# Will this change to a Trainium2 kernel pass its check?

The kernel runs 3 model parts in a row (internvit, dcn, santa) on the 8 cores of one Trainium2 chip. It is written with Tile and Bass and kept as a source tree under src/, which a build step joins into one file. The check builds it, runs it in the instruction-level simulator with the race detector on, and compares the outputs with a reference. The source before the change passes.

## The change

~~~diff
--- a/src/common/exchange.py
+++ b/src/common/exchange.py
@@ -12,8 +12,8 @@
         sem = self._sem()
         return sem, self.cc.remote_dma_broadcast_einops(out, mine, remote_sem=sem, repeat=pattern)
     def gather_shared(self, shared, out, mine):
-        self.landed(self.gather(shared[:, :, :], mine, "R p c -> S R p c"), shared[:, :, :])
-        self.tc.nc.sync.dma_start(out=out, in_=shared.rearrange("r p c -> p r c"))
+        self.landed(self.gather(shared[:, :, :], mine, "R p c -> S p R c"), shared[:, :, :])
+        self.tc.nc.sync.dma_start(out=out, in_=shared.rearrange("p r c -> p (r c)"))
     def swap(self, out, mine, pattern):
         sem = self._sem()
         return sem, self.cc.remote_dma_broadcast_einops(out, mine, remote_sem=sem, rearrange=pattern)
--- a/src/internvit/enter.py
+++ b/src/internvit/enter.py
@@ -16,14 +16,14 @@
         proj.scale_weights(col)
         proj.constants(pp[1][:, 1, :], col)
         warm(k, pp[2][:, 1, :], 12)
-        for b in range(8):
-            norm.scale(b)
-            norm.turn(b)
-            if b == 4:
-                xa = [norm.out[i] for i in range(4)]
-                f.pe.wait(proj.const, col)
-                heads = proj.heads(1, 0, pp[1][:, 0, :], xa)
-        proj.spread(1, 0, pp[1][:, 0, :], heads)
+        for b in range(9):
+            if b < 8:
+                norm.scale(b)
+            if b:
+                norm.turn(b - 1)
+        xa = [norm.out[i] for i in range(4)]
+        f.pe.wait(proj.const, col)
+        proj.spread(1, 0, pp[1][:, 0, :], proj.heads(1, 0, pp[1][:, 0, :], xa))
         xb = [norm.out[i] for i in range(4, 8)]
         proj.spread(0, 0, pp[1][:, 1, :], proj.heads(0, 0, pp[1][:, 1, :], xa))
         f.pe.wait(*proj.done[1, 0])
--- a/src/internvit/feed.py
+++ b/src/internvit/feed.py
@@ -19,10 +19,10 @@
         for i in range(4):
             ins = nc.scalar.activation(self.m.hid[:, 4 * g + i, :], self.banks[g][:, i, :], ACT.Gelu_apprx_tanh, bias=self.k.late.col(cfg.N + "b_up", 4 * g + i))
         self.out[g] = f.act.tick(ins)
-def down(k, f, m, pair, hid):
+def down(k, f, m, pair, hid, blocks=range(16)):
     nc = k.nc
     out = pair[:].rearrange("p b (m q) -> p (b m) q", m=4)
-    for j in range(16):
+    for j in blocks:
         w = k.stream.view(f"down{j // 4}")
         if hid:
             f.pe.wait(hid[j // 4])
--- a/src/internvit/ln1.py
+++ b/src/internvit/ln1.py
@@ -1,7 +1,7 @@
 import concourse.bass as bass
 from src.internvit import config as cfg
 from src.common.types import ACT, ALU, LOG_EXP, P
-DVE_COPIES = (3, 5)
+DVE_COPIES = (3, 6)
 def statistics(k, v):
     nc, ins, c = k.nc, k.ins, k.c
     with k.flows.section("vit_statistics") as f:
--- a/src/internvit/mlp.py
+++ b/src/internvit/mlp.py
@@ -1,7 +1,6 @@
 from src.internvit import config as cfg
 from src.internvit.feed import Up, down
 from src.internvit.norm2 import Half
-from src.common.pe import warm
 from src.common.types import ALU, GELU, wide
 def first(k, v, m):
     nc, pp = k.nc, k.arena.pp
@@ -30,8 +29,9 @@
         f.finish(b.varied, m.xhB, m.sqB, m.rsB, k.c.ones)
         f.finish(b.carried, m.rsB, m.cB, m.x2B, v.xb, m.db)
         f.finish(up.out[3], pp[0], pp[1])
-        share(k, f, m, "A", pp[2], down(k, f, m, pp[2], up.out), b.carried)
+        share(k, f, m, "A", pp[2], down(k, f, m, pp[2], up.out), b.carried, 0)
 def second_up(k, m, beside, fold):
+    pp = k.arena.pp
     with k.flows.section("vit_up_b") as f:
         beside(f)
         up = Up(k, f, m, "B")
@@ -39,19 +39,16 @@
             up.part(g)
             up.gelu(g)
         fold(f)
-        warm(k, k.arena.pp[2][:, 0, :], 40)
-        f.pool.wait(up.done[3])
-        add(k, f, m, "A")
-        m0 = up.done[3]
-        f.finish(m0, m.hB, *(k.stream.slot(f"up{j}") for j in range(4)))
-        f.finish(up.out[3], m.hid, k.late.cols, k.arena.pp[0], k.arena.pp[1])
-        f.end(k.arena.pp[2], k.c.ones, lanes=("pe",))
+        d = down(k, f, m, pp[3], up.out, range(8))
+        f.finish(d, m.hid, pp[3], *(k.stream.slot(f"down{j}") for j in range(2)))
+        f.finish(up.done[3], m.hB, *(k.stream.slot(f"up{j}") for j in range(4)))
+        f.finish(up.out[3], k.late.cols, pp[0], pp[1])
 def second_down(k, m):
     with k.flows.section("vit_down_b") as f:
-        done = down(k, f, m, k.arena.pp[3], None)
+        done = down(k, f, m, k.arena.pp[3], None, range(8, 16))
         k.stream.issue(f, "sd3", done)
-        share(k, f, m, "B", k.arena.pp[3], done, None)
-def share(k, f, m, h, pair, done, carried):
+        share(k, f, m, "B", k.arena.pp[3], done, None, 2)
+def share(k, f, m, h, pair, done, carried, first):
     nc = k.nc
     out = pair[:].rearrange("p b (m q) -> p (b m) q", m=4)
     ls = wide(k.late.block(cfg.N + "ls_m", cfg.KB), cfg.OWN)
@@ -62,11 +59,9 @@
     f.dve.wait(t)
     o = f.dve.tick(nc.vector.tensor_add(c[:], c[:], x2[:]))
     f.finish(o, c, x2, pair, k.late.cols)
-    f.finish(done, m.hid, *(k.stream.slot(f"down{j}") for j in range(4)))
-def add(k, f, m, h):
-    c, g, y = (getattr(m, n + h) for n in ("c", "g", "y0"))
-    f.finish(f.pool.tick(k.nc.gpsimd.tensor_tensor(y[:], c[:], g[:], ALU.add)), c, g, y)
-def total(k, m):
-    with k.flows.section("vit_total_b") as f:
-        add(k, f, m, "B")
+    f.finish(done, m.hid, *(k.stream.slot(f"down{j}") for j in range(first, 4)))
+def total(k, m, h):
+    with k.flows.section("vit_total_" + h) as f:
+        c, g, y = (getattr(m, n + h) for n in ("c", "g", "y0"))
+        f.finish(f.pool.tick(k.nc.gpsimd.tensor_tensor(y[:], c[:], g[:], ALU.add)), c, g, y)
 
--- a/src/santa/mlp.py
+++ b/src/santa/mlp.py
@@ -1,14 +1,16 @@
 from src.santa.down import down
 from src.santa.up import Norm, spread, up
+from src.common.pe import warm
 def run(k, s):
     nc, pp = k.nc, k.arena.pp
     with k.flows.section("santa_mlp") as f:
         rows = spread(k, f, s, pp[2])
+        warm(k, pp[3][:, 1, :], 16)
         norm = Norm(k, f, s, rows)
         hid = up(k, f, s, norm, [pp[i // 2][:, i % 2, :].rearrange("p (m q) -> p m q", m=2) for i in range(4)])
         f.sp.wait(norm.h[3])
         z, last = down(k, f, s, hid, [pp[2 + i // 2][:, i % 2, :] for i in range(4)])
-        f.finish(hid[-1], pp[0], pp[1], s.tt, s.mr, s.mv, s.rs, s.yall, s.st3all, k.tail.cols, k.c.eps5)
+        f.finish(hid[-1], pp[0], pp[1], s.tt, s.mr, s.mv, s.rs, s.yall, s.st3all, k.tail.cols, k.c.eps5, k.c.ones)
         f.finish(last[0], pp[2], pp[3])
         f.finish(last[1], pp[2], pp[3])
         f.finish(z, s.hid, s.h, k.c.identf, *(k.stream.slot(f"s{n}{j}") for n in "ud" for j in range(4)))
--- a/src/schedule.py
+++ b/src/schedule.py
@@ -26,7 +26,7 @@
     more += [(s, over("rows2", splan.ROWS_Y1, 8, 2)), (s, over("rows3", splan.ROWS_Y2, 10))]
     for layer, tensors in more:
         vars(layer).update(vars(tensors))
-    d.shared = {n + h: k.nc.dram_tensor(f"all_{n}{h}", [8, P, 512], BF16, addr_space="Shared") for n, h in (("h1", "A"), ("x1", "B"), ("h1", "B"))}
+    d.shared = {n + h: k.nc.dram_tensor(f"all_{n}{h}", [P, 8, 512], BF16, addr_space="Shared") for n in ("x1", "h1") for h in "AB"}
     k.early = Pack(k, vit.EARLY, v.pk0, v.cols0, v.cols0b)
     k.late = Pack(k, vit.LATE, v.pk1, v.cols1, v.cols1b)
     k.tail = Pack(k, dcn.COLUMNS + santa.COLUMNS, d.pk2, d.cols2)
@@ -46,7 +46,7 @@
         rows(o[0:P, :].rearrange("p (r c) -> p r c", r=8), s.every2[:])
         rows(o[P:192, :].rearrange("p (r c) -> p r c", r=8), s.every3[0:64])
 def arrivals(v, m, d, s):
-    return [v.mrall, v.gotA, v.gotB, *(getattr(m, n + h) for n in "hg" for h in "AB"), d.yT, d.x1allA, *d.shared.values(), d.stallA, d.stallB, d.h2allA, d.h2allB, s.st3all, s.yall, s.every0, s.every1, s.got0, s.got1, s.every2, s.every3]
+    return [v.mrall, v.gotA, v.gotB, *(getattr(m, n + h) for n in "hg" for h in "AB"), d.yT, *d.shared.values(), d.stallA, d.stallB, d.h2allA, d.h2allB, s.st3all, s.yall, s.every0, s.every1, s.got0, s.got1, s.every2, s.every3]
 def pair(line, out, mine):
     line.landed(line.to_sibling(out, mine), out)
 def run(k):
@@ -64,15 +64,17 @@
         vmlp.first(k, v, m)
         pair(line, m.hB[:, 1], m.hB[:, 0])
         pair(line, m.gA[:], m.sA[:])
+        vmlp.total(k, m, "A")
+        line.landed(line.gather(d.yT[:], m.y0A[:], "R p k j -> S p R k j"), d.yT[:])
         vmlp.second_up(k, m, lambda f: weights.load_rows(k, f, d, (s.bd, santa.N + "b_down")), lambda f: weights.fold(k, f))
-        line.landed(line.gather(d.yT[:], m.y0A[:], "R p k j -> S p R k j"), d.yT[:])
+        cross0.run(k, d)
+        for h in "AB":
+            for n in ("x1", "h1"):
+                t, src = getattr(d, f"{n}all{h}"), getattr(d, ("x1h" if n == "x1" else n) + h)
+                line.gather_shared(d.shared[n + h], t[:].rearrange("p r m c -> p (r m c)"), src[:].rearrange("p m c -> p (m c)"))
         vmlp.second_down(k, m)
         pair(line, m.gB[:], m.sB[:])
-        cross0.run(k, d)
-        line.landed(line.gather(d.x1allA[:], d.x1hA[:], "R p m c -> S p R m c"), d.x1allA[:])
-        for n, src, t in (("h1A", d.h1A, d.h1allA), ("x1B", d.x1hB, d.x1allB), ("h1B", d.h1B, d.h1allB)):
-            line.gather_shared(d.shared[n], t[:].rearrange("p r m c -> p r (m c)"), src[:].rearrange("p m c -> p (m c)"))
-        vmlp.total(k, m)
+        vmlp.total(k, m, "B")
         cross1.run(k, d)
         for h in "AB":
             for n, pattern in (("stall", "R p b c -> S p R b c"), ("h2all", "R p c -> S p R c")):
~~~

## Review

The diff moves calls in the run function of src/schedule.py and changes the layout of the shared DRAM tensors. This read asks in what order the sections, gathers and swaps are issued before the change, and where the tiles d, m and s are created.

~~~text
$ cat -n src/schedule.py | sed -n '1,80p'
1	from types import SimpleNamespace
2	from src.common import consts
3	from src.common.params import Pack
4	from src.common.types import BF16, P
5	from src.dcn import config as dcn
6	from src.dcn import cross0, cross1, finish, weights
7	from src.dcn import plan as dplan
8	from src.internvit import config as vit
9	from src.internvit import enter, half_b, ln1
10	from src.internvit import mlp as vmlp
11	from src.internvit import plan as vplan
12	from src.internvit.attend import Attend
13	from src.santa import config as santa
14	from src.santa import mlp as smlp
15	from src.santa import plan as splan
16	from src.santa.down import reduce
17	def setup(k):
18	    sem, ins = k.tc.alloc_semaphore, k.ins
19	    k.sems = SimpleNamespace(x=[sem(f"x{i}") for i in range(8)], own=[sem(f"own{i}") for i in range(2)], w=[sem(f"w{i}") for i in range(3)], early=sem("early"), late=sem("late"), tail=sem("tail"))
20	    consts.make(k)
21	    k.stream.plan(vit.loads(ins) + dcn.loads(ins) + santa.loads(ins), [*range(19), 0, 1, 6])
22	    place, over = k.arena.place, k.arena.over_slots
23	    v, m, d, s = place("vit", vplan.ENTER), place("mlp", vplan.MLP), place("dcn", dplan.PLACES), place("santa", splan.PLACES)
24	    more = [(d, place("dcn2", dplan.LATER)), (d, over("dcn3", dplan.OVER_UP, 2, 4)), (d, over("dcn4", dplan.OVER_C0, 10))]
25	    more += [(s, over("santa2", splan.OVER_UP, 2, 4)), (s, over("rows0", splan.ROWS_Y0A, 11)), (s, over("rows1", splan.ROWS_Y0B, 7))]
26	    more += [(s, over("rows2", splan.ROWS_Y1, 8, 2)), (s, over("rows3", splan.ROWS_Y2, 10))]
27	    for layer, tensors in more:
28	        vars(layer).update(vars(tensors))
29	    d.shared = {n + h: k.nc.dram_tensor(f"all_{n}{h}", [8, P, 512], BF16, addr_space="Shared") for n, h in (("h1", "A"), ("x1", "B"), ("h1", "B"))}
30	    k.early = Pack(k, vit.EARLY, v.pk0, v.cols0, v.cols0b)
31	    k.late = Pack(k, vit.LATE, v.pk1, v.cols1, v.cols1b)
32	    k.tail = Pack(k, dcn.COLUMNS + santa.COLUMNS, d.pk2, d.cols2)
33	    k.pid, k.spid = k.nc.vector.partition_id(), k.nc.sync.partition_id()
34	    return v, m, d, s
35	def store(k, s, i):
36	    o = k.outs[i]
37	    rows = lambda out, in_: k.nc.sync.dma_start(out=out, in_=in_, cond=k.spid == 0)
38	    if i == 0:
39	        rows(o[0:512, :].rearrange("(b p) c -> p b c", p=P), s.y0a[:])
40	        for h in range(2):
41	            rows(o[512:1024, 512 * h : 512 * h + 512].rearrange("(r q) c -> q r c", r=8), s.every0[64 * h : 64 * h + 64])
42	    elif i == 1:
43	        for b in range(4):
44	            rows(o.rearrange("(b p) (r c) -> b p r c", p=P, r=8)[b], s.every1[:, :, b, :])
45	    else:
46	        rows(o[0:P, :].rearrange("p (r c) -> p r c", r=8), s.every2[:])
47	        rows(o[P:192, :].rearrange("p (r c) -> p r c", r=8), s.every3[0:64])
48	def arrivals(v, m, d, s):
49	    return [v.mrall, v.gotA, v.gotB, *(getattr(m, n + h) for n in "hg" for h in "AB"), d.yT, d.x1allA, *d.shared.values(), d.stallA, d.stallB, d.h2allA, d.h2allB, s.st3all, s.yall, s.every0, s.every1, s.got0, s.got1, s.every2, s.every3]
50	def pair(line, out, mine):
51	    line.landed(line.to_sibling(out, mine), out)
52	def run(k):
53	    v, m, d, s = setup(k)
54	    pp, tiles = k.arena.pp, arrivals(v, m, d, s)
55	    att = Attend(k, v, (pp[0], pp[3]), [pp[2][:, i, :] for i in range(2)], [pp[1][:, i, :] for i in range(2)])
56	    with k.x.line(len(tiles), [t[tuple(slice(None) for _ in t.shape)] for t in tiles]) as line:
57	        ln1.statistics(k, v)
58	        line.landed(line.gather(v.mrall[:], v.mr[:], "R p c -> S p R c"), v.mrall[:])
59	        enter.run(k, v, att)
60	        line.landed(enter.to_owners(line, v.mixa, v.gotA), v.gotA[:])
61	        half_b.run(k, v, m, att)
62	        line.landed(enter.to_owners(line, v.mixb, v.gotB), v.gotB[:])
63	        pair(line, m.hA[:, 1], m.hA[:, 0])
64	        vmlp.first(k, v, m)
65	        pair(line, m.hB[:, 1], m.hB[:, 0])
66	        pair(line, m.gA[:], m.sA[:])
67	        vmlp.second_up(k, m, lambda f: weights.load_rows(k, f, d, (s.bd, santa.N + "b_down")), lambda f: weights.fold(k, f))
68	        line.landed(line.gather(d.yT[:], m.y0A[:], "R p k j -> S p R k j"), d.yT[:])
69	        vmlp.second_down(k, m)
70	        pair(line, m.gB[:], m.sB[:])
71	        cross0.run(k, d)
72	        line.landed(line.gather(d.x1allA[:], d.x1hA[:], "R p m c -> S p R m c"), d.x1allA[:])
73	        for n, src, t in (("h1A", d.h1A, d.h1allA), ("x1B", d.x1hB, d.x1allB), ("h1B", d.h1B, d.h1allB)):
74	            line.gather_shared(d.shared[n], t[:].rearrange("p r m c -> p r (m c)"), src[:].rearrange("p m c -> p (m c)"))
75	        vmlp.total(k, m)
76	        cross1.run(k, d)
77	        for h in "AB":
78	            for n, pattern in (("stall", "R p b c -> S p R b c"), ("h2all", "R p c -> S p R c")):
79	                t, src = getattr(d, n + h), getattr(d, n[:2] + h)
80	                line.landed(line.gather(t[:], src[:], pattern), t[:])
~~~

The read showed the old order: second_up, the yT gather, second_down, the gB swap, cross0, four gathers, total, cross1 (src/schedule.py 67-76), and tiles placed by place and over_slots. The diff edits gather_shared; this read asks how the line allots semaphores and lands a gather.

~~~text
$ cat -n src/common/exchange.py | sed -n '1,60p'
1	from contextlib import contextmanager
2	from concourse import mybir
3	from concourse.replica_groups import get_cc_xor_peer_info, get_hbm_peer
4	from src.common.types import CORES, GROUPS
5	class Line:
6	    def __init__(self, tc, cc):
7	        self.tc, self.cc, self.used = tc, cc, 0
8	    def _sem(self):
9	        self.used += 1
10	        return self.cc.sems[self.used - 1]
11	    def gather(self, out, mine, pattern):
12	        sem = self._sem()
13	        return sem, self.cc.remote_dma_broadcast_einops(out, mine, remote_sem=sem, repeat=pattern)
14	    def gather_shared(self, shared, out, mine):
15	        self.landed(self.gather(shared[:, :, :], mine, "R p c -> S R p c"), shared[:, :, :])
16	        self.tc.nc.sync.dma_start(out=out, in_=shared.rearrange("r p c -> p r c"))
17	    def swap(self, out, mine, pattern):
18	        sem = self._sem()
19	        return sem, self.cc.remote_dma_broadcast_einops(out, mine, remote_sem=sem, rearrange=pattern)
20	    def to_sibling(self, out, mine):
21	        sem = self._sem()
22	        for arm in self.tc.SwitchCoreId([mybir.EngineType.Pool], n=128):
23	            peer = get_hbm_peer(arm.pa)
24	            self.cc.remote_dma(out, mine, remote_sem=sem, pid=peer.peer_pid, routing_id=peer.peer_routing_id, dma_engine_mask=peer.peer_dma_mask)
25	        return sem, 16
26	    def to_first(self, slot, mine, every):
27	        sem = self._sem()
28	        route = lambda core, rank, node: get_cc_xor_peer_info(core, rank, node_id_4=node)
29	        total = sum(bin(route(r, r, 0).peer_dma_mask).count("1") for r in range(1, CORES))
30	        self.tc.nc.sync.dma_start(out=slot(0), in_=mine)
31	        for arm in self.tc.SwitchCoreId([mybir.EngineType.Pool], n=128):
32	            rank = arm.logical % CORES
33	            if rank:
34	                to = route(arm.logical, rank, arm.node_id_4)
35	                self.cc.remote_dma(slot(rank), mine, remote_sem=sem, pid=to.peer_pid, routing_id=to.peer_routing_id, dma_engine_mask=to.peer_dma_mask)
36	            else:
37	                self.cc.wait_inc(sem, total, acquire=[every[:]])
38	    def landed(self, arrival, *tiles):
39	        self.cc.wait_inc(arrival[0], arrival[1], acquire=list(tiles))
40	class Exchange:
41	    def __init__(self, k):
42	        self.k = k
43	    @contextmanager
44	    def line(self, n, outs):
45	        with self.k.tc.collective(replica_groups=GROUPS, sems=n, shared_outs=outs) as cc:
46	            yield Line(self.k.tc, cc)
~~~

As printed from src/schedule.py 22-26 and 54, k.arena gives place, over_slots and pp, and the diff now runs cross0 while pp[3] and the mlp tiles are alive. This read asks how src/common/arena.py places tiles.

~~~text
$ cat -n src/common/arena.py | sed -n '1,60p'
1	from types import SimpleNamespace
2	from concourse import mybir
3	from src.common.types import BF16, F32, P
4	SLOTS, SLOT_BYTES = 15, 8192
5	CONST_BYTES = 1536
6	LATE_SLOTS, LATE_AT = 4, 8192
7	RING_AT = 0
8	CONST_AT = RING_AT + SLOTS * SLOT_BYTES
9	WORK_AT = CONST_AT + CONST_BYTES
10	WORK_BYTES = 86 * 1024
11	TOTAL = WORK_AT + WORK_BYTES
12	SIZE = {F32: 4, BF16: 2}
13	class Arena:
14	    def __init__(self, nc, stack):
15	        self.nc = nc
16	        base = -(-nc.sbuf_base // 32) * 32
17	        stack.enter_context(nc.sbuf_tensor("arena", [P, TOTAL + 32], mybir.dt.uint8))
18	        assert base + TOTAL <= nc.sbuf_usable_end
19	        self.base = base
20	        self.ring = [self._at(f"ring{i}", [SLOT_BYTES // 2], BF16, RING_AT + i * SLOT_BYTES) for i in range(SLOTS)]
21	        self.ring += [self._at(f"ring{SLOTS + i}", [SLOT_BYTES // 2], BF16, WORK_AT + LATE_AT + i * SLOT_BYTES) for i in range(LATE_SLOTS)]
22	        self.pp = [nc.alloc_psum_tensor(f"pp{i}", [P, 2, 512], F32) for i in range(4)]
23	    def over_slots(self, layer, places, slot, n=1):
24	        return self.place(layer, places, RING_AT + slot * SLOT_BYTES, n * SLOT_BYTES)
25	    def _at(self, name, free, dtype, offset):
26	        return self.nc.alloc_sbuf_tensor_at(name, [P, *free], dtype, offset=self.base + offset)
27	    def place(self, layer, places, area=WORK_AT, limit=WORK_BYTES):
28	        out = SimpleNamespace()
29	        for name, (free, dtype, offset) in places.items():
30	            size = SIZE[dtype]
31	            for n in free:
32	                size *= n
33	            assert offset % 32 == 0 and offset + size <= limit, (layer, name, offset, size)
34	            setattr(out, name, self._at(f"{layer}_{name}", free, dtype, area + offset))
35	        return out
~~~

Tiles lie at fixed offsets of shared areas, each pp is two PSUM banks (src/common/arena.py 20-35), and Line takes its semaphores in sequence (exchange.py 8-10). As cross0 now precedes second_down, this read asks which bytes the dcn tiles take against the mlp tiles.

~~~text
$ cat -n src/dcn/plan.py | sed -n '1,70p'
1	from src.common.types import BF16, F32
2	PLACES = {
3	    "yT": ([8, 8, 64], BF16, 0),
4	    "x1hA": ([2, 256], BF16, 49152),
5	    "own": ([8, 2, 64], BF16, 55296),
6	    "x1A": ([2, 256], F32, 57344),
7	    "x1B": ([2, 256], F32, 63488),
8	    "x1hB": ([2, 256], BF16, 65536),
9	    "h1A": ([2, 256], BF16, 66560),
10	    "gn": ([256], BF16, 69632),
11	    "bn": ([256], BF16, 70144),
12	    "bd3": ([256], BF16, 70656),
13	    "bb": ([256], F32, 71168),
14	    "pk2": ([128], BF16, 72192),
15	    "cols2": ([47], F32, 72448),
16	    "stallA": ([8, 2, 6], F32, 76512),
17	    "stallB": ([8, 2, 6], F32, 76896),
18	    "st3": ([3, 6], F32, 77280),
19	    "stA": ([2, 6], F32, 77376),
20	    "stB": ([2, 6], F32, 77440),
21	    "mvA": ([2, 2], F32, 77504),
22	    "mvB": ([2, 2], F32, 77536),
23	    "rsA": ([2], F32, 77568),
24	    "rsB": ([2], F32, 77600),
25	    "bc0": ([2], F32, 77728),
26	    "h1B": ([2, 256], BF16, 77824),
27	    "h2allA": ([8, 256], BF16, 79872),
28	    "h2allB": ([8, 256], BF16, 83968),
29	}
30	OVER_UP = {
31	    "x1allA": ([8, 2, 256], BF16, 0),
32	    "x1allB": ([8, 2, 256], BF16, 8192),
33	    "h1allA": ([8, 2, 256], BF16, 16384),
34	    "h1allB": ([8, 2, 256], BF16, 24576),
35	}
36	OVER_C0 = {
37	    "x2A": ([2, 256], F32, 0),
38	    "x2B": ([2, 256], F32, 2048),
39	    "xpA": ([2, 256], F32, 4096),
40	    "xpB": ([2, 256], F32, 6144),
41	}
42	LATER = {
43	    "h2A": ([256], BF16, 45056),
44	    "h2B": ([256], BF16, 45568),
45	    "y1": ([4, 256], BF16, 47104),
46	    "y1T": ([2, 192], BF16, 49152),
47	}
~~~

src/schedule.py 23 places vplan.MLP in the work area that dplan.PLACES also uses. This read asks for the offsets of m.cB, m.x2B, m.sB, m.gB, m.y0B and m.hid, which second_down, the gB swap and total B use after the moved cross0.

~~~text
$ cat -n src/internvit/plan.py | sed -n '1,80p'
1	from src.common.types import BF16, F32
2	ENTER = {
3	    "xs": ([8, 1024], BF16, 0),
4	    "xn": ([3, 1024], BF16, 16384),
5	    "xnT": ([8, 1024], BF16, 22528),
6	    "xl": ([1024], BF16, 16384),
7	    "pT": ([4, 512], BF16, 81920),
8	    "rc": ([512], F32, 86016),
9	    "wraw": ([3, 8, 128], BF16, 79872),
10	    "ws": ([3, 8, 128], BF16, 45056),
11	    "qa": ([2, 1024], BF16, 51200),
12	    "ka": ([2, 1024], BF16, 55296),
13	    "va": ([2, 8, 128], BF16, 59392),
14	    "mixa": ([512], BF16, 63488),
15	    "mixb": ([512], BF16, 64512),
16	    "gotA": ([8, 64], BF16, 65536),
17	    "gotB": ([8, 64], BF16, 66560),
18	    "xo": ([1024], BF16, 67584),
19	    "xb": ([8, 128], F32, 69632),
20	    "pk0": ([128], BF16, 73728),
21	    "pk1": ([128], BF16, 73984),
22	    "cols0": ([18], F32, 74496),
23	    "cols0b": ([18], BF16, 74592),
24	    "cols1": ([64], F32, 74656),
25	    "cols1b": ([64], BF16, 74912),
26	    "vrow": ([128], BF16, 75168),
27	    "cqk": ([2], F32, 75424),
28	    "cqs": ([1], F32, 75456),
29	    "cv": ([128], F32, 75488),
30	    "st6": ([2, 6], F32, 76000),
31	    "mr": ([2], F32, 76064),
32	    "mrall": ([8, 2], F32, 76096),
33	    "mrs": ([8, 2], F32, 76224),
34	    "mneg": ([2, 4, 72], BF16, 76512),
35	}
36	MLP = {
37	    "hA": ([2, 8, 64], BF16, 79872),
38	    "xhA": ([8, 64], BF16, 81920),
39	    "xhB": ([8, 64], BF16, 82944),
40	    "sqA": ([8, 64], BF16, 83968),
41	    "sqB": ([8, 64], BF16, 84992),
42	    "rsA": ([64], F32, 86016),
43	    "rsB": ([64], F32, 86272),
44	    "x2A": ([8, 64], F32, 40960),
45	    "cA": ([8, 64], F32, 43008),
46	    "x2B": ([8, 64], F32, 45056),
47	    "cB": ([8, 64], F32, 47104),
48	    "sA": ([8, 64], BF16, 49152),
49	    "sB": ([8, 64], BF16, 50176),
50	    "hid": ([16, 128], BF16, 51200),
51	    "y0A": ([8, 64], BF16, 59392),
52	    "y0B": ([8, 64], BF16, 60416),
53	    "y0r": ([512], BF16, 61440),
54	    "hB": ([2, 8, 64], BF16, 67584),
55	    "ob": ([8], F32, 77664),
56	    "db": ([8], F32, 77696),
57	    "gA": ([8, 64], BF16, 77824),
58	    "gB": ([8, 64], BF16, 78848),
59	}
~~~

The diff runs src/dcn/cross0.py before second_down while pp[3] holds eight unfinished or finished blocks of down B. This read asks which PSUM banks, tiles, ring slots and engines cross0 uses.

~~~text
$ cat -n src/dcn/cross0.py | sed -n '1,80p'
1	import concourse.bass as bass
2	from src.dcn import config as cfg
3	from src.dcn import weights
4	from src.common.types import ACT, ALU, BF16, P
5	def product(k, f, bank, w, rhs, n):
6	    for m in range(2):
7	        for j in range(n):
8	            ins = k.nc.tensor.matmul(bank[:, m, :], w[:, j, m * P : (m + 1) * P], rhs(j), start=j == 0, stop=j == n - 1)
9	    return f.pe.tick(ins)
10	def four(ap):
11	    return ap.rearrange("p (r q) -> p r q", r=4)
12	def run(k, d):
13	    nc, pp = k.nc, k.arena.pp
14	    with k.flows.section("dcn_cross0") as f:
15	        const = weights.columns(k, f, d, pp[0][:, 0, :].bitcast(BF16))
16	        f.dve.wait(const)
17	        own = f.dve.tick(nc.vector.tensor_copy(d.own[:], d.yT[:, :, bass.ds((k.pid % 4) * 2, 2), :]))
18	        wc, wd = k.stream.view("c0"), k.stream.view("d1")
19	        marks = []
20	        for i, h in enumerate("AB"):
21	            x1, x1h, h1 = (getattr(d, n + h) for n in ("x1", "x1h", "h1"))
22	            zc, zd = (pp[j][:, i, :].rearrange("p (m q) -> p m q", m=2) for j in (2, 1))
23	            rhs = lambda j: d.yT[:, 4 * i : 4 * i + 4, j, :]
24	            z = product(k, f, zc, wc, rhs, 8)
25	            f.dve.wait(z, own)
26	            for m in range(2):
27	                ins = nc.vector.scalar_tensor_tensor(four(x1[:, m, :]), four(zc[:, m, :]), d.bc0[:, m : m + 1], d.own[:, 4 * i : 4 * i + 4, m, :], ALU.add, ALU.mult)
28	                f.act.wait(f.dve.tick(ins))
29	                xm = f.act.tick(nc.scalar.copy(x1h[:, m, :], x1[:, m, :]))
30	            f.finish(xm, x1, x1h)
31	            z = product(k, f, zd, wd, rhs, 8)
32	            f.act.wait(z, const)
33	            for m in range(2):
34	                ins = nc.scalar.activation(h1[:, m, :], zd[:, m, :], ACT.Relu, bias=k.tail.col(cfg.N + "b_d1", m))
35	            hm = f.act.tick(ins)
36	            f.finish(hm, h1)
37	        f.finish(hm, pp[0], pp[1], pp[2], d.own, d.bc0, d.bb, d.bn, d.bd3, d.pk2, d.cols2, k.c.ident)
38	        f.finish(z, d.yT, k.stream.slot("c0"), k.stream.slot("d1"))
~~~

cross0 takes pp[0] to pp[2] and not pp[3] (src/dcn/cross0.py 15-37), and its tiles miss m.cB, m.x2B and m.hid: d.own starts at 55296 where hid ends. d.h1B shares 77824 with m.gA. Open hazard: src/internvit/enter.py reorders scale, turn and heads; which waits order the norm against the banks?

~~~text
$ cat -n src/internvit/ln1.py | sed -n '1,80p'
1	import concourse.bass as bass
2	from src.internvit import config as cfg
3	from src.common.types import ACT, ALU, LOG_EXP, P
4	DVE_COPIES = (3, 5)
5	def statistics(k, v):
6	    nc, ins, c = k.nc, k.ins, k.c
7	    with k.flows.section("vit_statistics") as f:
8	        xl = f.load(f.sp, k.sems.own[0], v.xl[:], ins[cfg.N + "x"][bass.ds(k.spid * P, P), :])
9	        nc.scalar.preload_act_table_set(LOG_EXP)
10	        k.early.load(f, f.act, k.sems.early)
11	        e = f.load(f.act, k.sems.early, v.vrow[0:1, :], ins[cfg.N + "b_v"].rearrange("(o c) -> o c", o=1))
12	        f.finish(e, v.pk0, v.vrow)
13	        for b, n in enumerate("qkv"):
14	            f.finish(f.load(f.sp, k.sems.w[b], v.wraw[:, b], ins[cfg.N + "w_" + n].rearrange("(k p) c -> p k c", p=P)), v.wraw)
15	        for i in range(2):
16	            own = f.load(f.sp, k.sems.own[1], v.xo[64 * i : 64 * i + 64, :], ins[cfg.N + "x"][bass.ds(k.spid * cfg.OWN + cfg.HALF * i, cfg.OWN), :])
17	        f.finish(own, v.xo)
18	        f.finish(k.late.load(f, f.act, k.sems.late), v.pk1)
19	        f.dve.wait(xl)
20	        for i in range(2):
21	            m = f.dve.tick(nc.vector.bn_stats(v.st6[:, i, :], v.xl[:, 512 * i : 512 * i + 512]))
22	        f.dve.wait(m)
23	        m = f.dve.tick(nc.vector.bn_aggr(v.mr[:], v.st6[:]))
24	        f.act.wait(m)
25	        m = f.act.tick(nc.scalar.activation(v.mr[:, 1:2], v.mr[:, 1:2], ACT.Ln, bias=c.eps6[:]))
26	        f.act.wait(m)
27	        m = f.act.tick(nc.scalar.activation(v.mr[:, 1:2], v.mr[:, 1:2], ACT.Exp, scale=-0.5))
28	        f.finish(m, v.mr, v.xl, v.st6, c.eps6)
29	        fixed_parts(k, f, v)
30	def fixed_parts(k, f, v):
31	    nc = k.nc
32	    nc.gpsimd.memset(v.va[:, 0, :, 64:128], 1.0)
33	    f.finish(f.pool.tick(nc.gpsimd.memset(v.va[:, 1, :, 0:64], 1.0)), v.va)
34	    nc.vector.memset(v.mneg[:], 0.0)
35	    f.finish(f.dve.tick(nc.vector.memset(v.qa[64:128, :, :], 0.0)), v.qa, v.mneg)
36	    p = f.dve.tick(nc.vector.memset(v.ka[64:128, :, :], 0.0))
37	    f.dve.wait(p)
38	    f.finish(f.dve.tick(nc.vector.memset(v.ka[64:65, :, :], 1.0)), v.ka)
39	def xs_loads(k, f, v):
40	    f.dve.tick(k.nc.vector.tensor_copy(v.mrs[:], v.mrall[:]))
41	    there = (f.dve.sem, f.dve.n, f.dve.section)
42	    f.sp.wait(there)
43	    v.loaded = [f.load(f.sp, k.sems.x[b], v.xs[:, b, :], k.ins[cfg.N + "x"][b * P : (b + 1) * P, :]) for b in range(8)]
44	    f.dve.wait(there)
45	class Norm1:
46	    def __init__(self, k, f, v, banks):
47	        self.k, self.f, self.v, self.banks = k, f, v, banks
48	        self.scaled, self.turned, self.out = {}, {}, {}
49	    def scale(self, b):
50	        f, v, nc = self.f, self.v, self.k.nc
51	        f.dve.wait(v.loaded[b], self.turned.get(b - 3))
52	        self.scaled[b] = f.dve.tick(nc.vector.tensor_scalar(v.xn[:, b % 3, :], v.xs[:, b, :], v.mrs[:, b, 0:1], v.mrs[:, b, 1:2], ALU.subtract, ALU.mult))
53	    def turn(self, b):
54	        f, v, nc, k = self.f, self.v, self.k.nc, self.k
55	        n = len(self.banks)
56	        bank = self.banks[b % n]
57	        f.pe.wait(self.scaled[b], self.out.get(b - n))
58	        for j in range(cfg.KB):
59	            ins = nc.tensor.matmul(bank[:, j, :], v.xn[:, b % 3, j * P : (j + 1) * P], k.c.ident[:], start=True, stop=True)
60	        self.turned[b] = f.pe.tick(ins)
61	        lane, copy = (f.dve, nc.vector.tensor_copy) if b in DVE_COPIES else (f.act, nc.scalar.copy)
62	        lane.wait(self.turned[b])
63	        self.out[b] = lane.tick(copy(v.xnT[:, :, b * P : (b + 1) * P], bank))
~~~

scale(b) waits for turned[b-3] and turn(b) waits for scaled[b] and out[b-n] (src/internvit/ln1.py 49-63), and each mark exists in the new order as turn runs one block behind. This read asks which banks enter.py gives Norm1 and what the heads and spread wait for.

~~~text
$ cat -n src/internvit/enter.py | sed -n '1,62p'
1	from src.internvit.ln1 import Norm1, xs_loads
2	from src.internvit.qkv import Project
3	from src.common.pe import warm
4	from src.common.types import BF16
5	def to_owners(line, mix, got):
6	    return line.swap(got[:], mix[:].rearrange("p (s q) -> p s q", s=8), "R p s q -> s p R q")
7	def run(k, v, att):
8	    pp = k.arena.pp
9	    with k.flows.section("vit_attention") as f:
10	        xs_loads(k, f, v)
11	        k.stream.issue(f, "su0")
12	        norm = Norm1(k, f, v, [pp[i][:].rearrange("p b (k q) -> p (b k) q", k=4) for i in (0, 3)])
13	        proj = Project(k, f, v)
14	        vbank = [pp[2][:, i, :].rearrange("p (b c) -> p b c", b=4) for i in range(2)]
15	        col = k.early.turn(f, None, pp[1][:, 0, :].bitcast(BF16))
16	        proj.scale_weights(col)
17	        proj.constants(pp[1][:, 1, :], col)
18	        warm(k, pp[2][:, 1, :], 12)
19	        for b in range(8):
20	            norm.scale(b)
21	            norm.turn(b)
22	            if b == 4:
23	                xa = [norm.out[i] for i in range(4)]
24	                f.pe.wait(proj.const, col)
25	                heads = proj.heads(1, 0, pp[1][:, 0, :], xa)
26	        proj.spread(1, 0, pp[1][:, 0, :], heads)
27	        xb = [norm.out[i] for i in range(4, 8)]
28	        proj.spread(0, 0, pp[1][:, 1, :], proj.heads(0, 0, pp[1][:, 1, :], xa))
29	        f.pe.wait(*proj.done[1, 0])
30	        proj.spread(1, 1, pp[1][:, 0, :], proj.heads(1, 1, pp[1][:, 0, :], xb))
31	        turned = k.late.turn(f, norm.out[7], pp[3][:, 1, :].bitcast(BF16))
32	        ready = [m for marks in proj.done.values() for m in marks]
33	        att.max_unit(f, 0, 0, [*ready, norm.out[6]])
34	        proj.values(0, vbank[0], xa, 0)
35	        proj.values(0, vbank[0], xa, 1)
36	        att.max_unit(f, 0, 1, [turned])
37	        proj.values(1, vbank[1], xb, 0)
38	        proj.values(1, vbank[1], xb, 1)
39	        att.max_unit(f, 0, 2)
40	        f.pe.wait(*proj.done[0, 0])
41	        proj.spread(0, 1, pp[1][:, 1, :], proj.heads(0, 1, pp[1][:, 1, :], xb))
42	        att.max_unit(f, 0, 3)
43	        projected = att.projected(f)
44	        att.max_row(f, 0)
45	        att.mixfree = [proj.done[1, 1][1], proj.done[0, 1][1]]
46	        f.pe.wait(*proj.done["v", 1], proj.done[0, 1][0])
47	        att.stage(f, 0, True)
48	        att.stage(f, 1, True, v.mixa)
49	        att.stage(f, 2, True, v.mixa)
50	        last = att.read[att.blocks - 1]
51	        f.finish(att.mixfree[1], v.mixa, v.rc)
52	        f.finish(att.exps[att.blocks - 1], pp[2])
53	        f.finish(att.row[3], v.qa, pp[0], pp[3])
54	        f.finish(last, pp[1], v.qa, v.ka, v.va, v.pT, k.c.ident)
55	        f.finish(norm.scaled[7], v.xs, v.mrall, v.mrs)
56	        f.finish(norm.turned[7], v.xn)
57	        f.finish(projected, v.xnT)
58	        for mark in (*proj.scaled, proj.constant):
59	            f.finish(mark, v.wraw)
60	        f.finish(proj.done[0, 1][1], v.cqk, v.cqs, v.cv, v.cols0)
61	        f.finish(proj.done[0, 1][0], v.cqs, v.cqk)
62	        f.finish(turned, v.cols1, v.cols1b)
~~~

Every block's copy has its mark in norm.out (src/internvit/ln1.py 63). The diff drops m.hid from the up.out[3] finish in second_up and puts it under d, though down over range(8) waits for hid[0] and hid[1] alone. Which file defines finish, end and section?

~~~text
$ grep -rnE 'def (finish|end|section|wait|tick|load|issue|view|slot|warm|plan|heads|spread|values|part|gelu)\b|c\.ones|\.ones\b|for x in xn|f\.pe\.wait\(.*x' src
src/internvit/norm2.py:40:    def finish(self):
src/internvit/feed.py:8:    def part(self, g):
src/internvit/feed.py:16:    def gelu(self, g):
src/internvit/mlp.py:30:        f.finish(b.varied, m.xhB, m.sqB, m.rsB, k.c.ones)
src/internvit/mlp.py:48:        f.end(k.arena.pp[2], k.c.ones, lanes=("pe",))
src/internvit/half_b.py:43:        f.finish(a.varied, m.xhA, m.sqA, m.rsA, k.c.ones, v.gotA, k.c.ident, v.qa, v.ka, v.va, v.pT)
src/internvit/enter.py:63:        f.finish(att.rowed, v.mneg, v.ws, v.vrow, v.pk0, v.pk1, v.cols0b, k.c.ones)
src/internvit/attend.py:43:        f.pe.wait(self.row[s], self.exps.get(n - 2))
src/internvit/attend.py:53:        f.pe.wait(self.exps[n], self.mixfree[s % 2] if kb == 0 else None)
src/internvit/qkv.py:23:        m = self.constant = f.pe.tick(nc.tensor.matmul(o, c.ones[0:1, :], v.vrow[0:1, :], start=False, stop=True))
src/internvit/qkv.py:29:    def heads(self, i, half, bank, xt):
src/internvit/qkv.py:32:        f.pe.wait(*self.scaled, *xt)
src/internvit/qkv.py:36:    def spread(self, i, half, bank, m):
src/internvit/qkv.py:46:    def values(self, half, bank, xt, part):
src/internvit/qkv.py:48:        f.pe.wait(*self.scaled, *xt)
src/dcn/finish.py:65:        f.end(pp[0], k.c.ones, lanes=("pe",))
src/dcn/cross1.py:22:                    f.pe.wait(xm)
src/common/params.py:9:    def load(self, f, lane, sem):
src/common/norm.py:6:        ins = k.nc.tensor.matmul(out, k.c.ones[:], x[:, j, :], start=j == 0, stop=j == n - 1)
src/common/flow.py:7:    def tick(self, ins):
src/common/flow.py:11:    def wait(self, *marks):
src/common/flow.py:21:    def load(self, lane, sem, out, in_):
src/common/flow.py:25:    def finish(self, mark, *tensors):
src/common/flow.py:27:    def end(self, *tensors, lanes=ENGINES):
src/common/flow.py:38:    def section(self, name):
src/common/stream.py:7:    def plan(self, loads, slots):
src/common/stream.py:11:    def slot(self, key):
src/common/stream.py:13:    def view(self, key, part=0):
src/common/stream.py:19:    def issue(self, flow, upto, credit=None):
src/common/consts.py:20:        nc.vector.memset(c.ones[:], 1.0)
src/common/consts.py:23:        f.end(c.identf, c.ident, c.ones, c.eps6, c.eps5, lanes=("dve",))
src/common/pe.py:2:def warm(k, bank, n):
src/common/pe.py:4:        k.nc.tensor.matmul(bank[:, 0:P], k.c.ones[:], k.c.ones[:], start=True, stop=True)
src/santa/up.py:3:def spread(k, f, s, bank):
src/build.py:158:def load(name):
~~~

The grep put them in src/common/flow.py 7-38, and src/internvit/qkv.py 32 and 48 wait for each mark in xt, which covers the changed copy engine. As m.hid and pp[3] now cross from second_up to second_down, how does finish carry marks to a later section?

~~~text
$ cat -n src/common/flow.py | sed -n '1,62p'
1	from contextlib import contextmanager
2	ENGINES = ("pe", "act", "dve", "pool", "sp")
3	SETS = 3
4	class Lane:
5	    def __init__(self, eng, sem, section):
6	        self.eng, self.sem, self.section, self.n, self.seen = eng, sem, section, 0, {}
7	    def tick(self, ins):
8	        ins.then_inc(self.sem, 1)
9	        self.n += 1
10	        return (self.sem, self.n, self.section)
11	    def wait(self, *marks):
12	        for mark in marks:
13	            if mark is not None and mark[2] == self.section and self.seen.get(id(mark[0]), 0) < mark[1]:
14	                self.seen[id(mark[0])] = mark[1]
15	                self.eng.wait_ge(mark[0], mark[1])
16	class Flow:
17	    def __init__(self, done, lanes, section):
18	        self.done, self.lanes, self.section, self.loads = done, lanes, section, {}
19	        for name, lane in lanes.items():
20	            setattr(self, name, lane)
21	    def load(self, lane, sem, out, in_):
22	        lane.eng.dma_start(out=out, in_=in_).then_inc(sem, 16)
23	        self.loads[sem] = self.loads.get(sem, 0) + 16
24	        return (sem, self.loads[sem], self.section)
25	    def finish(self, mark, *tensors):
26	        self.done.setdefault(mark[:2], []).extend(t[:] for t in tensors)
27	    def end(self, *tensors, lanes=ENGINES):
28	        for name in lanes:
29	            if self.lanes[name].n:
30	                self.finish((self.lanes[name].sem, self.lanes[name].n), *tensors)
31	class Flows:
32	    def __init__(self, tc):
33	        nc = tc.nc
34	        self.tc, self.count = tc, 0
35	        self.engines = dict(pe=nc.tensor, act=nc.scalar, dve=nc.vector, pool=nc.gpsimd, sp=nc.sync)
36	        self.sems = [{e: tc.alloc_semaphore(f"{e}{i}") for e in ENGINES} for i in range(SETS)]
37	    @contextmanager
38	    def section(self, name):
39	        sems = self.sems[self.count % SETS]
40	        self.count += 1
41	        done = {}
42	        flow = Flow(done, {e: Lane(self.engines[e], sems[e], self.count) for e in ENGINES}, self.count)
43	        with self.tc.tile_critical(name=name, done=done):
44	            yield flow
45	            for lane in flow.lanes.values():
46	                if lane.n:
47	                    done.setdefault((lane.sem, lane.n), [])
48	            for sem, n in flow.loads.items():
49	                done.setdefault((sem, n), [])
~~~

finish only lists tensors under one mark, in the dict that section gives to tile_critical as done (src/common/flow.py 25-49); m.hid is under d, yet pp[0], where cross0 starts, stays with pp[1] under up.out[3]. Next, for the warm put into src/santa/mlp.py: which banks do spread and Norm write and read, on which engines?

~~~text
$ cat -n src/santa/up.py | sed -n '1,60p'
1	from src.santa import config as cfg
2	from src.common.types import ACT, ALU, GELU, P
3	def spread(k, f, s, bank):
4	    nc, c = k.nc, k.c
5	    for b in range(3):
6	        ins = nc.vector.bn_aggr(s.mv[:, b, :], s.st3all[:, :, b, :])
7	    m = f.dve.tick(ins)
8	    f.act.wait(m)
9	    r = f.act.tick(nc.scalar.activation(s.rs[:], s.mv[:, :, 1], ACT.Ln, bias=c.eps5[:]))
10	    f.act.wait(r)
11	    r = f.act.tick(nc.scalar.activation(s.rs[:], s.rs[:], ACT.Exp, scale=-0.5))
12	    nc.scalar.preload_act_table_set(GELU)
13	    f.pe.wait(m, r)
14	    for i in range(2):
15	        for b in range(3):
16	            col = s.mv[:, b, 0:1] if i == 0 else s.rs[:, b : b + 1]
17	            ins = nc.tensor.matmul(bank[:, i, 64 * b : 64 * b + 64], col.broadcast_to([P, P]), c.identf[:, 1::2], start=b == 0, stop=b == 2, skip_group_check=True)
18	    m = f.pe.tick(ins)
19	    f.dve.wait(m)
20	    return f.dve.tick(nc.vector.tensor_copy(s.mr[:], bank[:, :, 0:192]))
21	class Norm:
22	    def __init__(self, k, f, s, spread):
23	        self.k, self.f, self.s, self.spread, self.h = k, f, s, spread, {}
24	    def block(self, j):
25	        k, f, s, nc = self.k, self.f, self.s, self.k.nc
26	        t = s.tt[:, j % 4, :]
27	        f.dve.wait(self.spread, self.h.get(j - 4))
28	        m = f.dve.tick(nc.vector.tensor_tensor(t, s.yall[:, j // 2, j % 2, :], s.mr[:, 0, :], ALU.subtract))
29	        f.dve.wait(m)
30	        m = f.dve.tick(nc.vector.tensor_tensor(t, t, s.mr[:, 1, :], ALU.mult))
31	        f.act.wait(m)
32	        self.h[j] = f.act.tick(nc.scalar.activation(s.h[:, j, :], t, ACT.Identity, bias=k.tail.col(cfg.N + "b_m", j), scale=k.tail.col(cfg.N + "g_m", j)))
33	def up(k, f, s, norm, banks):
34	    nc = k.nc
35	    w = [k.stream.view(f"su{j}") for j in range(4)]
36	    def mul(m, j):
37	        return nc.tensor.matmul(banks[m // 2][:, m % 2, 0:192], w[j // 4][:, j % 4, m * P : (m + 1) * P], s.h[:, j, :], start=j == 0 and m % 2 == 0, stop=j == 15, skip_group_check=True)
38	    for j in range(12):
39	        norm.block(j)
40	        f.pe.wait(norm.h[j])
41	        for m in range(8):
42	            mul(m, j)
43	    for j in range(12, 16):
44	        norm.block(j)
45	    out = []
46	    for bank in range(4):
47	        for m in (2 * bank, 2 * bank + 1):
48	            for j in range(12, 16):
49	                f.pe.wait(norm.h[j])
50	                ins = mul(m, j)
51	        f.act.wait(f.pe.tick(ins))
52	        for m in (2 * bank, 2 * bank + 1):
53	            out.append(f.act.tick(nc.scalar.activation(s.hid[:, m, :], banks[bank][:, m % 2, 0:192], ACT.Gelu_apprx_tanh, bias=k.tail.col(cfg.N + "b_up", m))))
54	    return out
~~~

spread writes both banks of pp[2], up writes the four banks passed by src/santa/mlp.py, and neither touches pp[3], where the warm writes (src/santa/up.py 3-20, 33-54). Open for the moved down: does fold in second_up use pp[3], which start flags does down set, and where do stream issues take credit?

~~~text
$ grep -rnE 'pp\[3\]|arena\.pp|credit|issue\(|hid\[j|start=j|fold|self\.slots|self\.at|return f\.pe\.tick' src
src/internvit/norm2.py:18:                ins = nc.tensor.matmul(bank[:, m, :], w[j // 4][:, j % 4, m * P : (m + 1) * P], self.got[:, j, :], start=j == 0, stop=j == cfg.KB - 1)
src/internvit/feed.py:7:        self.banks = [k.arena.pp[g // 2][:, g % 2, :].rearrange("p (m q) -> p m q", m=4) for g in range(4)]
src/internvit/feed.py:14:                ins = nc.tensor.matmul(self.banks[g][:, i, :], w[j // 4][:, j % 4, c : c + P], self.h[:, :, j, :], start=j == 0, stop=j == cfg.KB - 1)
src/internvit/feed.py:28:            f.pe.wait(hid[j // 4])
src/internvit/feed.py:30:            ins = nc.tensor.matmul(out[:, i, :], w[:, j % 4, i * P : (i + 1) * P], m.hid[:, j, :], start=j == 0 and i % 4 == 0, stop=j == 15, skip_group_check=True)
src/internvit/feed.py:31:    return f.pe.tick(ins)
src/internvit/mlp.py:7:    nc, pp = k.nc, k.arena.pp
src/internvit/mlp.py:9:        b = Half(k, f, v, m, "B", pp[3][:, 1, 0:128], f.pool)
src/internvit/mlp.py:10:        o = b.project(pp[3][:, 0, :].rearrange("p (k q) -> p k q", k=8))
src/internvit/mlp.py:11:        k.stream.issue(f, "sd2", o)
src/internvit/mlp.py:28:        f.finish(b.rsm, pp[3], k.c.eps6)
src/internvit/mlp.py:34:def second_up(k, m, beside, fold):
src/internvit/mlp.py:41:        fold(f)
src/internvit/mlp.py:42:        warm(k, k.arena.pp[2][:, 0, :], 40)
src/internvit/mlp.py:47:        f.finish(up.out[3], m.hid, k.late.cols, k.arena.pp[0], k.arena.pp[1])
src/internvit/mlp.py:48:        f.end(k.arena.pp[2], k.c.ones, lanes=("pe",))
src/internvit/mlp.py:51:        done = down(k, f, m, k.arena.pp[3], None)
src/internvit/mlp.py:52:        k.stream.issue(f, "sd3", done)
src/internvit/mlp.py:53:        share(k, f, m, "B", k.arena.pp[3], done, None)
src/internvit/half_b.py:19:    pp = k.arena.pp
src/internvit/half_b.py:21:        xb = prepare(k, f, v, m, pp[3][:, 1, :].bitcast(BF16).rearrange("p (k q) -> p k q", k=8))
src/internvit/half_b.py:35:        warm(k, pp[3][:, 0, :], 24)
src/internvit/half_b.py:41:        f.finish(a.carried, m.x2A, m.cA, m.db, k.late.cols, pp[3])
src/internvit/half_b.py:42:        f.end(pp[3], lanes=("pe",))
src/internvit/enter.py:8:    pp = k.arena.pp
src/internvit/enter.py:11:        k.stream.issue(f, "su0")
src/internvit/enter.py:31:        turned = k.late.turn(f, norm.out[7], pp[3][:, 1, :].bitcast(BF16))
src/internvit/enter.py:53:        f.finish(att.row[3], v.qa, pp[0], pp[3])
src/internvit/qkv.py:19:                nc.tensor.matmul(bank[:, i : i + 1], v.wraw[:, i, j, :], self.cols.colb(cfg.N + "b_a", j), start=j == 0, stop=j == cfg.KB - 1)
src/internvit/qkv.py:22:            nc.tensor.matmul(o, self.cols.colb(cfg.N + "b_a", j).broadcast_to([P, P]), v.wraw[:, 2, j, :], start=j == 0, stop=False)
src/internvit/qkv.py:34:            ins = nc.tensor.matmul(bank, v.ws[:, i, j, :], v.xnT[:, j, s], start=j == 0, stop=j == cfg.KB - 1)
src/internvit/qkv.py:35:        return f.pe.tick(ins)
src/internvit/qkv.py:52:                ins = nc.tensor.matmul(bank[:, b, :], v.xnT[:, j, p * P : (p + 1) * P], v.ws[:, 2, j, :], start=j == 0, stop=j == cfg.KB - 1)
src/schedule.py:54:    pp, tiles = k.arena.pp, arrivals(v, m, d, s)
src/schedule.py:55:    att = Attend(k, v, (pp[0], pp[3]), [pp[2][:, i, :] for i in range(2)], [pp[1][:, i, :] for i in range(2)])
src/schedule.py:67:        vmlp.second_up(k, m, lambda f: weights.load_rows(k, f, d, (s.bd, santa.N + "b_down")), lambda f: weights.fold(k, f))
src/dcn/rows.py:3:    nc, pp = k.nc, k.arena.pp
src/dcn/cross0.py:8:            ins = k.nc.tensor.matmul(bank[:, m, :], w[:, j, m * P : (m + 1) * P], rhs(j), start=j == 0, stop=j == n - 1)
src/dcn/cross0.py:9:    return f.pe.tick(ins)
src/dcn/cross0.py:13:    nc, pp = k.nc, k.arena.pp
(67 lines in all)
~~~

The grep printed start and stop by absolute j in src/internvit/feed.py 30 and no pp[3] in cross0; it cut off at 40 of 67 lines and did not show the banks of fold or the code of the stream's issue. Does the check accept the changed kernel?

## Verdict

1. The change splits down B around cross0, makes the gathers earlier, sends x1A through shared DRAM, reorders Norm1 and adds a santa warm.
2. Norm1: scale(b) waits for turned[b-3], turn(b) for out[b-n] (ln1.py 51, 57); heads and values wait for each mark of xt (qkv.py 32, 48), so the copy of block 6 on DVE is covered.
3. PSUM: pp[3] keeps the partial sums; cross0 uses pp[0] to pp[2]. Start needs j==0 and stop j==15 (feed.py 30), so the second half goes on accumulating.
4. The hazard that weighs most: m.hid is listed under d, which waits for hid[0] and hid[1], while second_down reads blocks 8 to 15. pp[0] and late.cols stay under up.out[3]; cross0 starts in pp[0], so PE likely has passed that mark first. Tile's handling was not read.
5. SBUF: hid ends at 51200+4096=55296, where d.own begins; x1hA ends at 50176, where sB begins; h1B shares 77824 with gA, whose total now runs before cross0. x2B ends at 47104, where cB begins, and cB at 49152, where x1hA begins.
6. Shared layout [P, 8, 512] agrees on both sides; the number of arrivals stays the same, x1allA being replaced by one shared tensor.
7. The santa warm writes pp[3], which spread and up do not use (up.py 17, 37); ones is finished after PE.
8. Open: the banks of fold, the ring slots and the release of the slot of sd3; likely harmless.

Forecast: passes.

## The check

~~~text
tile_stack_internvit_dcn_santa.py: 34 modules, 1340 lines
Relative error of output 0 in the simulator: 2.823e-03
Relative error of output 1 in the simulator: 4.413e-03
Relative error of output 2 in the simulator: 5.022e-03
1 passed
~~~

## What the pass rests on

The check passed; the banks of fold and the handling of sd3 stayed unread. The marks up.out, given to down in second_up of src/internvit/mlp.py, now carry the order from GELU to PE inside one section. Does fold, which stands between them, make PE wait for ACT in src/dcn/weights.py?

~~~text
$ grep -rnE 'def |wait|tick|pp|psum|finish|matmul|scalar' src/dcn/weights.py
3:def fold(k, f):
8:        m = f.dve.tick(nc.vector.tensor_add(w[:, 0:8, :], w[:, 0:8, :], w[:, 8:16, :]))
9:        f.finish(m, k.stream.slot(key))
10:def load_rows(k, f, d, *more):
15:    f.finish(mark, d.pk2, *(t for t, _ in rows))
16:def columns(k, f, d, psum):
18:    m = k.tail.turn(f, None, psum)
19:    f.dve.wait(m)
20:    nc.vector.tensor_scalar(d.bc0[:], k.tail.block(cfg.N + "b_c0", 2), 1.0, None, ALU.add)
21:    return f.dve.tick(nc.vector.tensor_add(d.bb[:], d.bn[:], d.bd3[:]))
~~~

The diff's second_up calls down with up.out, whose loop was seen in part in src/internvit/feed.py 28-31. This read asks which waits Up.part and Up.gelu place on PE and ACT, so that the effect of dropping the marks is known.

~~~text
$ cat -n src/internvit/feed.py | sed -n '1,32p'
1	from src.internvit import config as cfg
2	from src.common.types import ACT, P
3	class Up:
4	    def __init__(self, k, f, m, half):
5	        self.k, self.f, self.m, self.done, self.out = k, f, m, {}, {}
6	        self.h = getattr(m, "h" + half)
7	        self.banks = [k.arena.pp[g // 2][:, g % 2, :].rearrange("p (m q) -> p m q", m=4) for g in range(4)]
8	    def part(self, g):
9	        k, f, nc = self.k, self.f, self.k.nc
10	        w = [k.stream.view(f"up{g // 2 * 2 + i}") for i in range(2)]
11	        for i in range(4):
12	            c = (g % 2 * 4 + i) * P
13	            for j in range(cfg.KB):
14	                ins = nc.tensor.matmul(self.banks[g][:, i, :], w[j // 4][:, j % 4, c : c + P], self.h[:, :, j, :], start=j == 0, stop=j == cfg.KB - 1)
15	        self.done[g] = f.pe.tick(ins)
16	    def gelu(self, g):
17	        f, nc = self.f, self.k.nc
18	        f.act.wait(self.done[g])
19	        for i in range(4):
20	            ins = nc.scalar.activation(self.m.hid[:, 4 * g + i, :], self.banks[g][:, i, :], ACT.Gelu_apprx_tanh, bias=self.k.late.col(cfg.N + "b_up", 4 * g + i))
21	        self.out[g] = f.act.tick(ins)
22	def down(k, f, m, pair, hid, blocks=range(16)):
23	    nc = k.nc
24	    out = pair[:].rearrange("p b (m q) -> p (b m) q", m=4)
25	    for j in blocks:
26	        w = k.stream.view(f"down{j // 4}")
27	        if hid:
28	            f.pe.wait(hid[j // 4])
29	        for i in range(8):
30	            ins = nc.tensor.matmul(out[:, i, :], w[:, j % 4, i * P : (i + 1) * P], m.hid[:, j, :], start=j == 0 and i % 4 == 0, stop=j == 15, skip_group_check=True)
31	    return f.pe.tick(ins)
~~~

The changed second_up and second_down were seen only as diff hunks. This read asks for their exact lines in src/internvit/mlp.py, where down is called with up.out and m.hid is finished.

~~~text
$ cat -n src/internvit/mlp.py | sed -n '28,66p'
28	        f.finish(b.sqm, m.xhB)
29	        f.finish(b.varied, m.xhB, m.sqB, m.rsB, k.c.ones)
30	        f.finish(b.carried, m.rsB, m.cB, m.x2B, v.xb, m.db)
31	        f.finish(up.out[3], pp[0], pp[1])
32	        share(k, f, m, "A", pp[2], down(k, f, m, pp[2], up.out), b.carried, 0)
33	def second_up(k, m, beside, fold):
34	    pp = k.arena.pp
35	    with k.flows.section("vit_up_b") as f:
36	        beside(f)
37	        up = Up(k, f, m, "B")
38	        for g in range(4):
39	            up.part(g)
40	            up.gelu(g)
41	        fold(f)
42	        d = down(k, f, m, pp[3], up.out, range(8))
43	        f.finish(d, m.hid, pp[3], *(k.stream.slot(f"down{j}") for j in range(2)))
44	        f.finish(up.done[3], m.hB, *(k.stream.slot(f"up{j}") for j in range(4)))
45	        f.finish(up.out[3], k.late.cols, pp[0], pp[1])
46	def second_down(k, m):
47	    with k.flows.section("vit_down_b") as f:
48	        done = down(k, f, m, k.arena.pp[3], None, range(8, 16))
49	        k.stream.issue(f, "sd3", done)
50	        share(k, f, m, "B", k.arena.pp[3], done, None, 2)
51	def share(k, f, m, h, pair, done, carried, first):
52	    nc = k.nc
53	    out = pair[:].rearrange("p b (m q) -> p (b m) q", m=4)
54	    ls = wide(k.late.block(cfg.N + "ls_m", cfg.KB), cfg.OWN)
55	    c, x2, s = (getattr(m, n + h) for n in ("c", "x2", "s"))
56	    f.dve.wait(done, carried)
57	    f.finish(f.dve.tick(nc.vector.tensor_mul(s[:], out[:, :, 64:128], ls)), s)
58	    t = f.dve.tick(nc.vector.tensor_mul(c[:], out[:, :, 0:64], ls))
59	    f.dve.wait(t)
60	    o = f.dve.tick(nc.vector.tensor_add(c[:], c[:], x2[:]))
61	    f.finish(o, c, x2, pair, k.late.cols)
62	    f.finish(done, m.hid, *(k.stream.slot(f"down{j}") for j in range(first, 4)))
63	def total(k, m, h):
64	    with k.flows.section("vit_total_" + h) as f:
65	        c, g, y = (getattr(m, n + h) for n in ("c", "g", "y0"))
66	        f.finish(f.pool.tick(k.nc.gpsimd.tensor_tensor(y[:], c[:], g[:], ALU.add)), c, g, y)
~~~

fold ticks on DVE and the printed lines of src/dcn/weights.py 3-9 show no wait for PE; Up.part has no wait for the GELU ticks of ACT either (src/internvit/feed.py 8-15). The wait on hid[j // 4] at feed.py 28 is thus the guard in second_up. What does the check say once second_up passes no marks?

In src/internvit/mlp.py line 42 the marks up.out make PE wait for the GELU ticks of ACT before down reads m.hid blocks 0 to 7 in the same section. Before the change a section boundary ordered GELU B and down B. With None in place of up.out, PE runs the eight blocks directly after Up.part without any wait for the GELU ticks of ACT, and the race detector should report a read of m.hid by PE against the write by the activation on ACT.

~~~diff
--- a/src/internvit/mlp.py
+++ b/src/internvit/mlp.py
@@ -39,7 +39,7 @@
             up.part(g)
             up.gelu(g)
         fold(f)
-        d = down(k, f, m, pp[3], up.out, range(8))
+        d = down(k, f, m, pp[3], None, range(8))
         f.finish(d, m.hid, pp[3], *(k.stream.slot(f"down{j}") for j in range(2)))
         f.finish(up.done[3], m.hB, *(k.stream.slot(f"up{j}") for j in range(4)))
         f.finish(up.out[3], k.late.cols, pp[0], pp[1])
~~~

Data race: the simulator should stop with RaceCondition between the matmul of down on PE (feed.py 30) and the GELU activation on ACT (feed.py 20), both on m.hid. The build should succeed.

~~~text
tile_stack_internvit_dcn_santa.py: 34 modules, 1340 lines
E   concourse.bass_interp.WorkerRaceCondition: Worker process crashed during simulation: 1 (exit code 1), 2 (exit code 1), 5 (exit code 1)
E   Worker 1 raised bass_rust.RaceCondition: Single-core race (core 0)
E   READ(timed_kernel/mlp_hid_177) without proper synchronization with prior op WRITE(timed_kernel/mlp_hid_177) which is Activation instruction #87, but this READ is only synchronized with Activation instructions through #86.
E   Prior Instruction I-1975 : ACT Activation wait:S[pe1]>=8 out=[dt.bfloat16@timed_kernel/mlp_hid_177_set:[[2048, 128], [1, 128]]] in=[dt.float32@pp0_set:[[1024, 128], [1, 128]], dt.float32@timed_kernel/vit_cols1_153_set+32:[[64, 128], [1, 1]], 1, 0] func=ActivationFunctionType.Gelu_apprx_tanh  layer=timed_kernel
E   Current Instruction I-2092 :  PE Matmult wait:S[pe1]>=8 out=[dt.float32@pp3_set:[[1024, 128], [1, 128]]] in=[dt.bfloat16@timed_kernel/mlp_hid_177_set:[[2048, 128], [1, 128]], dt.bfloat16@timed_kernel/ring6_100_set:[[4096, 128], [1, 128]]] start_tensor_calc=True stop_tensor_calc=False tile_size=(128, 128) tile_position=(0, 0)  layer=timed_kernel
E   Prior WRITE AP: PhysicalAccessPattern(ap=[[2048, 128], [1, 128]], offset=0, dtype=dt.bfloat16, dynamic_ap_info=None, memref='timed_kernel/mlp_hid_177', memsetref='timed_kernel/mlp_hid_177_set', shape_register=None, bass_ap=None)
E   Current READ AP: PhysicalAccessPattern(ap=[[2048, 128], [1, 128]], offset=0, dtype=dt.bfloat16, dynamic_ap_info=None, memref='timed_kernel/mlp_hid_177', memsetref='timed_kernel/mlp_hid_177_set', shape_register=None, bass_ap=None)
E   Shadow view of prior WRITE:263
E   Shadow view of current READ:263
E   Prior Instruction Traceback:
E     File "test_sim_stack_internvit_dcn_santa.py", line 1161, in test_tile_stack_internvit_dcn_santa
E       _rtest()
E     File "test_sim_stack_internvit_dcn_santa.py", line 867, in test_tile_stack_internvit_dcn_santa
E       _ret = tile_stack_internvit_dcn_santa_kernel(tc, ins, outs)
E     File "src/main.py:23, in tile_stack_internvit_dcn_santa_kernel
E       schedule__run(k)
E     File "src/schedule.py:69, in schedule__run
E       internvit_mlp__second_up(k, m, lambda f: dcn_weights__load_rows(k, f, d, (s.bd, santa_config__N + "b_down")), lambda f: dcn_weights__fold(k, f))
E     File "src/internvit/mlp.py:40, in internvit_mlp__second_up
E       up.gelu(g)
E     File "src/internvit/feed.py:20, in gelu
E       ins = nc.scalar.activation(self.m.hid[:, 4 * g + i, :], self.banks[g][:, i, :], common_types__ACT.Gelu_apprx_tanh, bias=self.k.late.col(internvit_config__N + "b_up", 4 * g + i))
E   Current Instruction Traceback:
E     File "test_sim_stack_internvit_dcn_santa.py", line 1161, in test_tile_stack_internvit_dcn_santa
E       _rtest()
E     File "test_sim_stack_internvit_dcn_santa.py", line 867, in test_tile_stack_internvit_dcn_santa
E       _ret = tile_stack_internvit_dcn_santa_kernel(tc, ins, outs)
E     File "src/main.py:23, in tile_stack_internvit_dcn_santa_kernel
E       schedule__run(k)
E     File "src/schedule.py:69, in schedule__run
E       internvit_mlp__second_up(k, m, lambda f: dcn_weights__load_rows(k, f, d, (s.bd, santa_config__N + "b_down")), lambda f: dcn_weights__fold(k, f))
E     File "src/internvit/mlp.py:42, in internvit_mlp__second_up
E       d = internvit_feed__down(k, f, m, pp[3], None, range(8))
E     File "src/internvit/feed.py:30, in internvit_feed__down
E       ins = nc.tensor.matmul(out[:, i, :], w[:, j % 4, i * common_types__P : (i + 1) * common_types__P], m.hid[:, j, :], start=j == 0 and i % 4 == 0, stop=j == 15, skip_group_check=True)
E   caused by RuntimeError: in instruction I-2092: OpDebugInfo(OpDebugInfoData { op_name: None, tensorizer_id: None, filename: Some("tile_stack_internvit_dcn_santa.py"), lineno: Some(985), bass_funcname: Some("internvit_feed__down"), kernel_name: Some("test_tile_stack_internvit_dcn_santa:timed_kernel"), 
E   (The other workers' errors are in this exception's `raised`, and on stderr.)
1 failed
~~~

## Why

In src/internvit/mlp.py the changed second_up runs down on blocks 0 to 7 of m.hid in the section that also writes them with GELU on ACT. It passes up.out, so src/internvit/feed.py line 28 makes PE wait for hid[0] and hid[1]. With None in that place, the simulator reported RaceCondition on mlp_hid: the Matmult on PE read what ACT Activation #87 writes, while synchronized only through #86. That run isolates this wait alone; the Norm1 order, the warm, the shared layout, the earlier gathers and the order of GELU against blocks 8 to 15 rest on the passing run. In these sources, where GELU and down shared a section, passing up.out held, and None, tried in second_up, failed; where down B stood in a later section, None held.

Read before the verdict: src/schedule.py:1-80, src/common/exchange.py:1-60, src/common/arena.py:1-60, src/dcn/plan.py:1-70, src/internvit/plan.py:1-80, src/dcn/cross0.py:1-80, src/internvit/ln1.py:1-80, src/internvit/enter.py:1-62, src/common/flow.py:1-62, src/santa/up.py:1-60.
